# Will this change to a Trainium2 kernel pass its check?

The kernel runs 3 model parts in a row (gemma, jetmoe, whisper) on the 8 cores of one Trainium2 chip. It is written with Tile and Bass and kept as a source tree under src/, which a build step joins into one file. The check builds it, runs it in the instruction-level simulator with the race detector on, and compares the outputs with a reference. The source before the change passes.

## The change

~~~diff
--- a/src/gemma/body.py
+++ b/src/gemma/body.py
@@ -57,15 +57,16 @@
     play(k, order, STAGES, steps)
 def projection_and_norm(k):
     order = """
-        share:0:y a3 o1 a3* o1* load_up warm:4:4 residual:0 share:1:y o2 input:0 share:0:x o2* share:2:y residual:1 o3
-        input:1 share:1:x o3* share:3:y warm:4:4 residual:2
+        share:0:y a3 o1 a3* o1* load_up share:1:y warm:4:6 residual:0 o2 input:0 share:0:x o2* residual:1 o3 share:2:y
+        input:1 share:1:x o3*
     """
     play(k, order, STAGES, k.steps)
 def first_units(k):
     k.hidden_tiles()
     steps = tokens(k, s=mlp_scale) | {f"u{t}": gate_up(k, 0, t, t) for t in range(NT)}
     order = """
-        u0 input:2 share:2:x u0 residual:3 u0 s0 input:3 share:3:x load_second u1 s0* u0* u1 s1 u1 s1* u1* u2 u2 u2 s2
+        u0 share:3:y residual:2 u0 input:2 share:2:x residual:3 u0 s0 input:3 share:3:x load_second u1 s0* u0* u1 s1 u1
+        s1* u1* u2 u2 u2 s2
     """
     play(k, order, STAGES, steps)
     load_gate_up(k, 2, None)
~~~

## Review

The change reorders the step strings of projection_and_norm and first_units in src/gemma/body.py. What do the whole orders before and after these two functions hold, and where do the steps share, residual, input and warm get their definitions?

~~~text
$ cat -n src/gemma/body.py | sed -n '1,80p'
1	from src.common.exchange import open_exchange
2	from src.common.hw import ACT, DVE, P
3	from src.common.order import play, run
4	from src.common.products import keep_warm
5	from src.common.vectors import one_plus
6	from src.gemma.attention import attend
7	from src.gemma.config import KD, NT
8	from src.gemma.down import down, finish, make_gain, send_x1
9	from src.gemma.loads import (
10	    load_attention, load_down, load_first_up, load_gate_up, load_owned_gain,
11	)
12	from src.gemma.mlp import gate_up, gate_up_pipeline
13	from src.gemma.oproj import make_gains, mlp_input, mlp_scale, output_projection, residual, share
14	from src.gemma.qkv import (
15	    input_scale, input_stats, load_tables, make_mask, project_k, project_q, project_v, rotary_tables, rotate_k,
16	    transpose_x,
17	)
18	def x_on_dve(k, t):
19	    transpose_x(k, t, range(3), DVE)
20	def x_on_both(k, t):
21	    transpose_x(k, t, (0, 1), DVE)
22	    transpose_x(k, t, (2,), ACT)
23	def load_up(k):
24	    load_first_up(k, k.projected)
25	def load_second_group(k):
26	    load_gate_up(k, 1, k.last_x1T)
27	STAGES = dict(
28	    warm=keep_warm, x=x_on_dve, xx=x_on_both, stats=input_stats, scale=input_scale, rotate=rotate_k,
29	    gains=make_gains, load_up=load_up, share=share, residual=residual, input=mlp_input,
30	    load_second=load_second_group,
31	)
32	def tokens(k, **stages):
33	    return {f"{name}{t}": stage(k, t) for name, stage in stages.items() for t in range(NT)}
34	def prologue(k):
35	    received = [*k.k_raw, *k.v, *k.mixT, k.rows, *k.shares, *k.h_main, *k.h_rest]
36	    k.ex = open_exchange(k, received, 24, 6, "a")
37	    load_attention(k)
38	    k.program.rank(DVE)
39	    k.c.make_ones()
40	    load_tables(k)
41	    k.program.rank(ACT)
42	    k.c.make_zeros()
43	    keep_warm(k, 9, 7)
44	    k.c.make_identity()
45	    make_mask(k)
46	    k.ga = one_plus(k, "mid", "ga", k.ga_raw[:], [P, KD])
47	    k.c.make_identity32()
48	    play(k, "x:0 stats:0 warm:4:4 xx:1 stats:1 scale:0", STAGES)
49	def attention(k):
50	    k.steps = steps = tokens(k, q=project_q, a=attend, o=output_projection)
51	    for u in range(2):
52	        steps |= {f"k{u}": project_k(k, u), f"v{u}": project_v(k, u), f"rot{u}": rotary_tables(k, u)}
53	    order = """
54	        k0* v0* xx:2 xx:3 stats:2 stats:3 rot0 k1* rot0* rotate:0 scale:1 v1* rot1
55	        q0* rot1* q1 a0 q1* a0 q2 a1 a0* rotate:1 q2* a1 q3 q3 gains a1* a2 q3* o0 a2 a3 o0* a2*
56	    """
57	    play(k, order, STAGES, steps)
58	def projection_and_norm(k):
59	    order = """
60	        share:0:y a3 o1 a3* o1* load_up warm:4:4 residual:0 share:1:y o2 input:0 share:0:x o2* share:2:y residual:1 o3
61	        input:1 share:1:x o3* share:3:y warm:4:4 residual:2
62	    """
63	    play(k, order, STAGES, k.steps)
64	def first_units(k):
65	    k.hidden_tiles()
66	    steps = tokens(k, s=mlp_scale) | {f"u{t}": gate_up(k, 0, t, t) for t in range(NT)}
67	    order = """
68	        u0 input:2 share:2:x u0 residual:3 u0 s0 input:3 share:3:x load_second u1 s0* u0* u1 s1 u1 s1* u1* u2 u2 u2 s2
69	    """
70	    play(k, order, STAGES, steps)
71	    load_gate_up(k, 2, None)
72	    load_down(k)
73	    load_owned_gain(k)
74	    play(k, "u3 s2* u2* u3 s3 u3 s3* u3*", STAGES, steps)
75	    k.ex.settle()
76	    k.free("w0", "mix")
77	def other_units(k, between):
78	    for n in range(NT, 3 * NT):
79	        g, t = divmod(n, NT)
80	        gate_up_pipeline(k, g, t, n)
~~~

Lines 58-76 show both orders, and lines 27-31 map the stages to share, residual, mlp_input and keep_warm; share:3:y moves from projection_and_norm into first_units, after hidden_tiles. What do share, residual, mlp_input and mlp_scale in src/gemma/oproj.py allocate and send?

~~~text
$ cat -n src/gemma/oproj.py | sed -n '1,80p'
1	import concourse.bass as bass
2	from src.common.hw import ALU, BF16, DVE, P
3	from src.common.norms import rsqrt_of_parts, rsqrt_of_rows, share_row, square_sum
4	from src.common.products import accumulate, combine, scaled_sum, take_blocks, take_scaled, transpose_all
5	from src.common.vectors import TokenRow, feature_blocks, one_plus, spread
6	from src.gemma.config import COLS, EPS, ROOT_D
7	def make_gains(k):
8	    k.g_a2 = one_plus(k, "mid", "g_a2", spread(k, k.g2_raw[:], "gain_a")[:], [P, COLS])
9	    k.gm = one_plus(k, "mid", "gm", k.gm_raw[:], [P, 2])
10	    k.gr = one_plus(k, "mid", "gr", k.gr_raw[:], [16, 2])
11	def mine(k, t, n):
12	    at = 6 + "yx".index(n)
13	    return k.r[t][:, at : at + 1]
14	def share(k, t, n):
15	    if n == "x":
16	        k.ex.gather(k.shares[t][:], mine(k, t, n))
17	        return
18	    at = 32 * t
19	    k.last_row = share_row(k, mine(k, t, n), k.row[at : at + 1, :], k.rows[at : at + 8, :], k.ex)
20	def mean_share(k, values, total):
21	    square_sum(k.nc, values, total, k.junk[:, 0 : values.shape[1]], ROOT_D)
22	def output_projection(k, t):
23	    y = k.psum("y", [P, COLS], turn=t)
24	    pairs = [(k.mixT[t][:, i // 2, i % 2, :], k.wo[:, i, :]) for i in range(16)]
25	    accumulate(k.nc, y[:], pairs[:8], stop=False)
26	    yield
27	    k.projected = accumulate(k.nc, y[:], pairs[8:], start=False)
28	    mean_share(k, y[:], mine(k, t, "y"))
29	    combine(k.nc, k.yg[t][:], y[:], k.g_a2[:], ALU.mult)
30	def scale(k, t, n):
31	    if n == "y":
32	        return rsqrt_of_rows(k, "sum_y", k.rows, slice(32 * t, 32 * t + 8), k.r[t][:, 0:2], EPS)
33	    r = k.r[t][:, 2:3]
34	    rsqrt_of_parts(k.nc, r, k.shares[t][:, :, 0], EPS, k.added[t][:], k.c.minus_half[:])
35	    return r
36	def residual(k, t):
37	    r = scale(k, t, "y")
38	    scaled_sum(k.nc, k.x1[:, t, :], k.yg[t][:], r, k.x[t][:, bass.ds(k.program.rank(DVE) * COLS, COLS)])
39	    mean_share(k, k.x1[:, t, :], mine(k, t, "x"))
40	def mlp_input(k, t):
41	    nc, ident = k.nc, k.c.ident[:]
42	    main, rest = feature_blocks(k.x1[:, t, 0:256], 2), feature_blocks(k.x1[:, t, 256:288], 2)
43	    ps = k.psum("x1T", [P, 4, P], BF16)
44	    transpose_all(nc, ident, [(ps[:, j, :], main[:, j, :]) for j in range(2)])
45	    transpose_all(nc, ident, [(ps[0:16, 2 + j, :], rest[:, j, :]) for j in range(2)])
46	    a, b = k.x1T[t]
47	    take_blocks(nc, DVE, a, ps[:, 0:2, :], k.gm)
48	    k.ex.everyone(k.h_main[t][:].rearrange("p (R j) q -> p R j q", j=2), a[:], "R p j q -> S p R j q")
49	    for j in range(2):
50	        k.last_x1T = take_scaled(nc, DVE, b[:, j, :], ps[0:16, 2 + j, :], k.gr[:, j : j + 1])
51	    k.ex.gather_in_turn(k.h_rest[t][:], b[:])
52	def mlp_scale(k, t):
53	    row, r = TokenRow(k, "r2", [k.diag[:, n, :] for n in range(2)]), scale(k, t, "x")
54	    row.diagonal(r)
55	    row.remainder(r)
56	    yield
57	    row.spread()
58	    row.keep(k.r2[:, t, :], DVE)
~~~

Lines 27-31 of src/gemma/body.py name the stages, and play from src/common/order.py runs the order strings. How does play treat a bare step, a starred step and an argument such as share:3:y?

~~~text
$ cat -n src/common/order.py | sed -n '1,60p'
1	def run(steps, count=None):
2	    while count is None or count > 0:
3	        try:
4	            next(steps)
5	        except StopIteration:
6	            return
7	        if count is not None:
8	            count -= 1
9	def play(k, order, stages, steps=(), background=None):
10	    for word in order.split():
11	        name, *args = word.rstrip("*-").split(":")
12	        if name in steps:
13	            run(steps[name], None if word.endswith("*") else 1)
14	        elif background is not None and name in background.units:
15	            background.unit(name, load=not word.endswith("-"))
16	        else:
17	            stages[name](k, *(int(arg) if arg.isdigit() else arg for arg in args))
18	class Background:
19	    def __init__(self, stream, units, reads):
20	        self.stream, self.units, self.reads = stream, units, reads
21	        self.evacuate, self.pending, self.last = None, None, None
22	        self.loads, self.rate = [], 1
23	    def unit(self, name, load=True):
24	        assert self.pending not in self.reads(name), (self.pending, name)
25	        last, evacuate = self.units.pop(name)()
26	        self.settle()
27	        self.evacuate, self.pending, self.last = evacuate, name, last or self.last
28	        if self.loads and load:
29	            self.stream.behind(self.loads[: self.rate], self.last)
30	            del self.loads[: self.rate]
31	    def settle(self):
32	        if self.evacuate:
33	            self.evacuate()
34	        self.evacuate, self.pending = None, None
~~~

Line 13 of src/common/order.py advances a step once when bare and to its end when starred, so the change alters the emission order; by the diff it also drops one warm:4:4 and turns the other into warm:4:6. Lines 18-19 of src/gemma/oproj.py send share y through share_row with the rows of k.row and k.rows and set k.last_row. In src/common/norms.py, what does share_row write and send?

~~~text
$ cat -n src/common/norms.py | sed -n '1,80p'
1	from src.common.hw import ACT, AF, ALU, AX, P
2	from src.common.products import product, take
3	def square_sum(nc, values, total, junk, root=None):
4	    how = {} if root is None else dict(scale=root)
5	    return nc.scalar.activation(out=junk, in_=values, func=AF.Square, accum_out=total, **how)
6	def power(nc, out, values, minus_half):
7	    nc.gpsimd.tensor_tensor(out=out, in0=values, in1=minus_half, op=ALU.pow)
8	def rsqrt_of_parts(nc, out, parts, eps, scratch, minus_half):
9	    n = parts.shape[1]
10	    nc.vector.tensor_scalar(
11	        out=scratch[:, 1 : n + 1], in0=parts, scalar1=1.0, scalar2=eps, op0=ALU.mult, op1=ALU.add,
12	        accum_out=scratch[:, 0:1],
13	    )
14	    power(nc, out, scratch[:, 0:1], minus_half)
15	def share_row(k, column, row, rows, exchange):
16	    ps = k.psum("row", [1, P])
17	    product(k.nc, ps[:], column, k.c.ident32[:])
18	    written = take(k.nc, ACT, row, ps[:])
19	    exchange.gather_rows(rows, row)
20	    return written
21	def rsqrt_of_rows(k, use, rows, eight, out, eps):
22	    ps = k.psum(use, [P, 1])
23	    product(k.nc, ps[:], rows[eight, :], k.c.ones32[eight, 0:1])
24	    k.nc.vector.tensor_scalar_add(out[:, 0:1], ps[:], eps)
25	    power(k.nc, out[:, 1:2], out[:, 0:1], k.c.minus_half[:])
26	    return out[:, 1:2]
27	def rsqrt_by_root(nc, out, squares, width, eps, scratch):
28	    nc.scalar.activation(out=scratch, in_=squares, func=AF.Sqrt, scale=1.0 / width, bias=eps)
29	    nc.vector.reciprocal(out, scratch)
30	def rsqrt_by_exp(nc, out, variance, **eps):
31	    nc.scalar.activation(out=out, in_=variance, func=AF.Ln, scale=1.0, **eps)
32	    nc.scalar.activation(out=out, in_=out, func=AF.Exp, scale=-0.5)
33	def mean_and_variance(nc, values, out, stats, cuts):
34	    for n, (lo, hi) in enumerate(zip(cuts, cuts[1:])):
35	        last = nc.vector.bn_stats(out=stats[:, n, :], in_=values[:, lo:hi])
36	    nc.vector.bn_aggr(out=out, in_=stats)
37	    return last
38	def center_and_scale(nc, out, values, mean, rstd, parts=2):
39	    width = values.shape[1] // parts
40	    for lo in range(0, width * parts, width):
41	        nc.vector.tensor_scalar(
42	            out=out[:, lo : lo + width], in0=values[:, lo : lo + width], scalar1=mean, scalar2=rstd,
43	            op0=ALU.subtract, op1=ALU.mult,
44	        )
45	def sum_of_parts(nc, out, parts):
46	    nc.vector.tensor_reduce(out=out, in_=parts.rearrange("t r c -> t c r"), axis=AX, op=ALU.add)
47	def variance_of_sums(nc, minus_mean, mean_square, mean, variance, eps):
48	    nc.vector.tensor_scalar(out=mean, in0=minus_mean, scalar1=-1.0, scalar2=None, op0=ALU.mult)
49	    nc.vector.scalar_tensor_tensor(
50	        out=variance, in0=minus_mean, scalar=mean, in1=mean_square, op0=ALU.mult, op1=ALU.add
51	    )
52	    nc.vector.tensor_scalar(out=variance, in0=variance, scalar1=0.0, scalar2=eps, op0=ALU.max, op1=ALU.add)
~~~

Line 19 of src/gemma/oproj.py sets k.last_row and line 50 sets k.last_x1T, and line 65 of src/gemma/body.py calls k.hidden_tiles before the moved share:3:y. Where in src are last_row, last_x1T, projected, hidden_tiles and the tiles row, rows and shares set or read?

~~~text
$ grep -rnE 'last_row|last_x1T|k\.projected|hidden_tiles|\.rows\b|\.row\b|k\.shares|self\.shares|k\.yg|self\.yg|\.free\(' src
src/jetmoe/down.py:45:        nc.tensor.wait_ge(p.rows[g - 1], 2)
src/jetmoe/down.py:57:    take(k.nc, which, dst, src).then_inc(p.rows[g], 1)
src/jetmoe/body.py:81:            done(p.rows[groups[-1]], 2, k.y_send[i])
src/jetmoe/body.py:82:        done(p.rows[N_GROUPS - 1], 2, k.yw, k.c.ident, k.hid, *k.bank)
src/jetmoe/body.py:109:    k.free("hs_all")
src/jetmoe/body.py:116:    k.free(*(f"slot{i}" for i in range(k.ring.n)))
src/jetmoe/layer.py:29:        self.free("gates")
src/jetmoe/layer.py:47:        self.free("xT")
src/jetmoe/overflow.py:46:    k.free("dense", "dense_w")
src/schedule.py:35:        gemma.free("late", "rows", "sums", "pair", "got", "parts", "x1_own")
src/schedule.py:38:        moe.free("ws")
src/schedule.py:40:        gemma.free("next")
src/schedule.py:49:        moe.free(*(region for region in moe.map.regions if region not in ("near", "next")))
src/gemma/body.py:24:    load_first_up(k, k.projected)
src/gemma/body.py:26:    load_gate_up(k, 1, k.last_x1T)
src/gemma/body.py:35:    received = [*k.k_raw, *k.v, *k.mixT, k.rows, *k.shares, *k.h_main, *k.h_rest]
src/gemma/body.py:65:    k.hidden_tiles()
src/gemma/body.py:76:    k.free("w0", "mix")
src/gemma/body.py:82:            k.free("w1")
src/gemma/layer.py:63:        self.yg = [tile("w2", f"yg{t}", [P, COLS], F32) for t in range(NT)]
src/gemma/layer.py:70:        self.row, self.rows = tile("mid", "row", [P, P], F32), tile("mid", "rows", [P, P], F32)
src/gemma/layer.py:71:        self.shares = [tile("mid", f"shares{t}", [P, N_CORES, 1], F32) for t in range(NT)]
src/gemma/layer.py:83:    def hidden_tiles(self):
src/gemma/layer.py:84:        self.free("wo")
src/gemma/layer.py:87:        self.free("h2", "w2", "wr", "mid")
src/gemma/layer.py:103:        self.free("w_down", "hid")
src/gemma/loads.py:42:    k.free(f"w{g}")
src/gemma/loads.py:50:    k.free("x", "xT", "w_in")
src/gemma/oproj.py:16:        k.ex.gather(k.shares[t][:], mine(k, t, n))
src/gemma/oproj.py:19:    k.last_row = share_row(k, mine(k, t, n), k.row[at : at + 1, :], k.rows[at : at + 8, :], k.ex)
src/gemma/oproj.py:27:    k.projected = accumulate(k.nc, y[:], pairs[8:], start=False)
src/gemma/oproj.py:29:    combine(k.nc, k.yg[t][:], y[:], k.g_a2[:], ALU.mult)
src/gemma/oproj.py:32:        return rsqrt_of_rows(k, "sum_y", k.rows, slice(32 * t, 32 * t + 8), k.r[t][:, 0:2], EPS)
src/gemma/oproj.py:34:    rsqrt_of_parts(k.nc, r, k.shares[t][:, :, 0], EPS, k.added[t][:], k.c.minus_half[:])
src/gemma/oproj.py:38:    scaled_sum(k.nc, k.x1[:, t, :], k.yg[t][:], r, k.x[t][:, bass.ds(k.program.rank(DVE) * COLS, COLS)])
src/gemma/oproj.py:50:        k.last_x1T = take_scaled(nc, DVE, b[:, j, :], ps[0:16, 2 + j, :], k.gr[:, j : j + 1])
src/common/arena.py:65:        self.free(*self.regions)
src/common/program.py:28:        self.map.free(*regions)
~~~

The grep shows that hidden_tiles frees wo at line 84 of src/gemma/layer.py, and that row and rows lie in mid at line 70, freed at line 87; no reader of last_row was printed besides its writer. Where does layer.py place its tiles, and from where does it take its regions and banks?

~~~text
$ cat -n src/gemma/layer.py | sed -n '1,80p'
1	from src.common.hw import ALU, AX, BF16, DVE, F32, N_CORES, P
2	from src.common.products import take
3	from src.common.program import Layer
4	from src.gemma.config import COLS, D, FC, GROUP, HD, KD, NG, NT, OWN, T
5	from src.gemma.plan import BANKS, REGIONS
6	class Gemma(Layer):
7	    def __init__(self, program, out):
8	        super().__init__(program, "gemma", out, REGIONS, BANKS)
9	        self.w_all, self.w_main = {}, {}
10	        self.own_rows = self.nc.dram_tensor("gemma_own_rows", [T, COLS], BF16)
11	        self.spare = None
12	        self.weight_tiles()
13	        self.attention_tiles()
14	        self.mlp_tiles()
15	    def weight_tiles(self):
16	        tile = self.tile
17	        self.ga_raw = tile("mid", "ga_raw", [P, KD])
18	        self.rot_raw = tile("w1", "rot_raw", [P, 2, NT, P])
19	        self.x = [tile("x", f"x{t}", [P, D]) for t in range(NT)]
20	        self.wq = tile("w_in", "wq", [P, KD, HD])
21	        self.wk = tile("w_in", "wk", [P, KD, P])
22	        self.wv = tile("w_in", "wv", [P, KD, P])
23	        self.wo = tile("wo", "wo", [P, 16, COLS])
24	        self.g2_raw = tile("w1", "g2_raw", [1, COLS])
25	        self.g_m2_raw = tile("rows", "g_m2_raw", [P, COLS])
26	        self.gm_raw = tile("mid", "gm_raw", [P, 2])
27	        self.gr_raw = tile("mid", "gr_raw", [16, 2])
28	        self.w_rest = {
29	            name: [tile("wr", f"{name}_rest{n}", [P, 2, width]) for n, width in enumerate((GROUP, FC - GROUP))]
30	            for name in ("w_gate", "w_up")
31	        }
32	        for name in ("w_gate", "w_up"):
33	            self.keep_columns(name, 0, tile("w0", f"{name}0", [P, 16, GROUP]))
34	    def keep_columns(self, name, g, w):
35	        self.w_all[name, g], self.w_main[name, g] = w, [w[:, :, P * j : P * j + P] for j in range(3)]
36	    def attention_tiles(self):
37	        tile = self.tile
38	        self.xT = [tile("xT", f"xT{u}", [P, KD, 256]) for u in range(2)]
39	        self.mixT = [tile("mix", f"mixT{t}", [P, N_CORES, 2, P]) for t in range(NT)]
40	        self.h_main = [tile("h2", f"h_main{t}", [P, 16, P]) for t in range(NT)]
41	        self.h_rest = [tile("h2", f"h_rest{t}", [P, 2, P]) for t in range(NT)]
42	        self.cs = tile("w1", "cs", [P, 3, T])
43	        self.rot = tile("w1", "rot", [P, 2, NT, P])
44	        self.k_mine = [tile("w2", f"k_mine{u}", [P, 256]) for u in range(2)]
45	        self.v_mine = [tile("w2", f"v_mine{u}", [P, 2, P]) for u in range(2)]
46	        self.k_raw = [tile("w1", f"k_raw{u}", [P, 2, 256]) for u in range(2)]
47	        self.kT = [tile("w1", f"kT{u}", [P, 2, 256]) for u in range(2)]
48	        self.v = [tile("w1", f"v{u}", [P, 2, 2, P]) for u in range(2)]
49	        self.tmp_k = [tile("w1", f"tmp_k{i}", [P, 2, 256]) for i in range(2)]
50	        self.tmp_q = [tile("w1", f"tmp_q{i}", [P, 2, P]) for i in range(2)]
51	        self.q_raw = [tile("w1", f"q_raw{i}", [P, 2, P]) for i in range(2)]
52	        self.qT = [tile("w2", f"qT{t}", [P, 2, P]) for t in range(NT)]
53	        self.mix = [tile("w2", f"mix{t}", [P, 2, P]) for t in range(NT)]
54	        self.att = [
55	            {
56	                "th": tile("w2", f"th{i}", [P, 384], F32),
57	                "p": tile("w2", f"p{i}", [P, 384]),
58	                "pT": tile("w2", f"pT{i}", [P, 3, P]),
59	                "st": tile("mid", f"st{i}", [P, 8], F32),
60	            }
61	            for i in range(2)
62	        ]
63	        self.yg = [tile("w2", f"yg{t}", [P, COLS], F32) for t in range(NT)]
64	        self.junk = tile("late", "junk", [P, COLS])
65	        self.junk_x = tile("w2", "junk_x", [P, D])
66	        for name in ("sx", "sx_eps", "ra"):
67	            setattr(self, name, tile("mid", name, [P, NT], F32))
68	    def mlp_tiles(self):
69	        tile = self.tile
70	        self.row, self.rows = tile("mid", "row", [P, P], F32), tile("mid", "rows", [P, P], F32)
71	        self.shares = [tile("mid", f"shares{t}", [P, N_CORES, 1], F32) for t in range(NT)]
72	        self.added = [tile("mid", f"added{t}", [P, N_CORES + 1], F32) for t in range(NT)]
73	        self.r = [tile("late", f"r{t}", [P, 9], F32) for t in range(NT)]
74	        self.x1 = tile("late", "x1", [P, NT, COLS])
75	        self.x1T = [(tile("mid", f"x1T{t}", [P, 2, P]), tile("mid", f"x1r{t}", [16, 2, P])) for t in range(NT)]
76	        self.r2 = tile("mid", "r2", [P, NT, P], F32)
77	        self.diag = tile("mid", "diag", [P, 2, P])
78	        gate = tile("mid", "gate", [P, 3, P], F32)
79	        self.gu = [
80	            {"gate": gate, "gelu": tile("mid", f"gelu{i}", [P, 3, P]), "up": tile("mid", f"up{i}", [P, 3, P])}
~~~

The new order of first_units runs share:3:y and residual:2 between the first two runs of u0. Which k.h_main and k.h_rest tiles, PSUM tiles and engines does gate_up in src/gemma/mlp.py use, and where does it yield?

~~~text
$ cat -n src/gemma/mlp.py | sed -n '1,70p'
1	from src.common.hw import AF, ALU, P
2	from src.common.products import accumulate, combine
3	from src.common.sync import in_turn, section
4	from src.gemma.config import KD
5	NAMES = ("gate", "up")
6	def pairs(k, name, g, t, j):
7	    w, rest, f = k.w_main[f"w_{name}", g][j], k.w_rest[f"w_{name}"][g > 0], P * (3 * max(g - 1, 0) + j)
8	    main = [(w[:, kk, :], k.h_main[t][:, kk, :]) for kk in range(16)]
9	    return main + [(rest[:, kk, f : f + P], k.h_rest[t][:, kk, :]) for kk in range(KD - 16)]
10	def evacuation(k, ps, g, t, n):
11	    nc, b, h = k.nc, k.gu[n % 2], k.hid[t, g]
12	    r2 = k.r2[:, t : t + 1, :].to_broadcast([P, 3, P])
13	    return (
14	        lambda: combine(nc, b["gate"][:], ps["gate"][:], r2, ALU.mult),
15	        lambda: nc.scalar.activation(out=b["gelu"][:], in_=b["gate"][:], func=AF.Gelu_apprx_tanh),
16	        lambda: combine(nc, b["up"][:], ps["up"][:], r2, ALU.mult),
17	        lambda: combine(nc, h[:], b["gelu"][:], b["up"][:], ALU.mult),
18	    )
19	def gate_up(k, g, t, n):
20	    ps = {name: k.psum(name, [P, 3, P], turn=n) for name in NAMES}
21	    for j in range(3):
22	        for name in NAMES:
23	            accumulate(k.nc, ps[name][:, j, :], pairs(k, name, g, t, j))
24	        yield
25	    for step in evacuation(k, ps, g, t, n):
26	        step()
27	def gate_up_pipeline(k, g, t, n):
28	    nc = k.nc
29	    ps = {name: k.psum(name + "_pipe", [P, 3, P], turn=n) for name in NAMES}
30	    b, h = k.gu[n % 2], k.hid[t, g]
31	    pe, dve, act = k.sems.engines("pe", "dve", "act")
32	    scale_gate, gelu, scale_up, multiply = evacuation(k, ps, g, t, n)
33	    with section(k.tc, f"gate_up{n}") as done:
34	        done(pe, 2, *(k.w_all[f"w_{name}", g] for name in NAMES), *(rest[1] for rest in k.w_rest.values()), k.h_main[t], k.h_rest[t])
35	        done(dve, 1, ps["gate"])
36	        done(dve, 2, ps["up"], k.r2)
37	        done(act, 1, b["gate"])
38	        done(dve, 3, b["gelu"], b["up"], h)
39	        for name in NAMES:
40	            for j in range(3):
41	                last = accumulate(nc, ps[name][:, j, :], pairs(k, name, g, t, j))
42	            last.then_inc(pe, 1)
43	        in_turn(pe, [(nc.vector, scale_gate, dve)])
44	        in_turn(dve, [(nc.scalar, gelu, act)])
45	        in_turn(pe, [(nc.vector, scale_up, dve)], first=1)
46	        nc.vector.wait_ge(act, 1)
47	        in_turn(dve, [(nc.vector, multiply, dve)], first=1)
~~~

Line 84 of layer.py frees wo inside hidden_tiles, after which the new order still runs share:3:y and residual:2 and uses row in mid, yg in w2 and several PSUM tags. Which PSUM banks does BANKS in src/gemma/plan.py give to row, sum_y, y, x1T, gate and up?

~~~text
$ cat -n src/gemma/plan.py | sed -n '1,80p'
1	from src.common.arena import SLOT, area
2	REGIONS = dict(
3	    late=area("A", 0, 4416),
4	    rows=area("B"),
5	    mid=area("C"),
6	    x=area("D0"),
7	    xT=area("D1"),
8	    w_in=area("D2"),
9	    mix=area("D3"),
10	    wo=area("E"),
11	    h2=area("F"),
12	    wr=area("G"),
13	    w0=area("H0"),
14	    w1=area("H1"),
15	    w2=area("H2"),
16	    w_down=area("D0 D1 D2", 0, 41472),
17	    x1_own=area("D2", 15872, 2304),
18	    hid=area("E"),
19	    sums=area("C", 2 * SLOT, 1152),
20	    pair=area("H2", 0, 2304),
21	    got=area("F"),
22	    parts=area("G"),
23	    own=area("D0", 0, 4608),
24	    next=area("H2", 4736, 18432),
25	)
26	BANKS = dict(
27	    xT=(0, 1, 6), rot=7, k=2, v=3, q=(4, 5), scores=6, pT=1, mix=7,
28	    gain_a=3, row=5, y=(2, 3), sum_y=0, x1T=0, r2=6,
29	    gate=(4, 2), up=(5, 3),
30	    gate_pipe=(0, 2, 4), up_pipe=(1, 3, 5),
31	    y2=(0, 1, 2, 3, 4, 5), sum_y2=7,
32	)
~~~

Hazard one: line 29 of plan.py gives up bank 5 at turn 0 and line 28 gives row bank 5, and u0 stays unevacuated when share:3:y now takes row. Hazard two: warm on bank 6. The grep also printed src/schedule.py; under what scheduling does it run first_units?

~~~text
$ cat -n src/schedule.py | sed -n '1,60p'
1	from src.common.hw import P, POOL
2	from src.common.order import run
3	from src.gemma import body as gemma_body
4	from src.gemma.config import NT
5	from src.gemma.down import keep_own, store as store_rows
6	from src.gemma.layer import Gemma
7	from src.jetmoe import body as jetmoe_body
8	from src.jetmoe.combine import collect, store as store_moe
9	from src.jetmoe.config import D as MOE_WIDTH, TB
10	from src.jetmoe.dispatch import spare_columns
11	from src.jetmoe.layer import Jetmoe
12	from src.jetmoe.loads import load_gates, load_shared, load_shared_down
13	from src.jetmoe.route import route
14	from src.whisper import body as whisper_body
15	from src.whisper.config import D as TEXT_WIDTH, T as TEXT_TOKENS
16	from src.whisper.layer import Whisper
17	def schedule(program):
18	    with program.tc.manual_schedule():
19	        gemma = Gemma(program, program.outs[0])
20	        gemma_body.prologue(gemma)
21	        gemma_body.attention(gemma)
22	        moe = Jetmoe(program, program.outs[1], gemma.own_rows)
23	        gemma_body.projection_and_norm(gemma)
24	        gemma_body.first_units(gemma)
25	        load_gates(moe)
26	        load_shared(moe)
27	        feed(moe, range(4, 9))
28	        routing = route(moe)
29	        gemma_body.other_units(gemma, beside_units(moe, routing))
30	        gemma_body.output(gemma, beside_output(gemma, moe, routing))
31	        jetmoe_body.last_tile(moe)
32	        store_rows(gemma, NT - 1)
33	        feed(moe, (3, 11))
34	        gemma.ex_out.settle()
35	        gemma.free("late", "rows", "sums", "pair", "got", "parts", "x1_own")
36	        jetmoe_body.connect(moe, [P, TEXT_WIDTH])
37	        jetmoe_body.shared_expert(moe)
38	        moe.free("ws")
39	        feed(moe, (9, 10), [i for i in range(9, len(moe.ring.pieces)) if i != 11])
40	        gemma.free("next")
41	        moe.routed_tiles()
42	        keep_own(gemma)
43	    jetmoe_body.routed_expert(moe)
44	    text = Whisper(program, program.outs[2], moe.following[0:TEXT_TOKENS, :])
45	    with program.tc.manual_schedule():
46	        jetmoe_body.down_and_sums(moe, lambda: whisper_body.first_stages(text))
47	        gemma.map.close()
48	        moe.map.let_go()
49	        moe.free(*(region for region in moe.map.regions if region not in ("near", "next")))
50	        whisper_body.token_path(text, lambda: collect(moe), lambda: store_moe(moe))
51	def feed(moe, slots, pieces=None):
52	    moe.slots(*slots)
53	    moe.ring.feed(f"ring{slots[0]}", pieces or slots)
54	def beside_units(moe, routing):
55	    def between(n):
56	        if n == NT:
57	            moe.program.rank(POOL)
58	        elif n == 2 * NT:
59	            feed(moe, (0,))
60	            load_shared_down(moe)
~~~

Line 18 of src/schedule.py opens manual_schedule and line 24 runs first_units inside it. Whether the scheduler may move the row product past the u0 matmuls decides if a wait on bank 5 closes a cycle. Where do docs describe the order that manual_schedule keeps on an engine?

~~~text
$ grep -rnE 'manual_schedule|program order|Deadlock detected' docs
(library or docs, not printed)
~~~

The docs grep pointed to lines 184-206 of 02-tile.md. What does that page say about a pool slot whose release is written behind the instruction that needs it?

~~~text
$ cat -n docs/trainium-docs/programming-models/02-tile.md | sed -n '182,210p'
(library or docs, not printed)
~~~

The class TokenRow, used by mlp_scale, was not read; hazard two asks whether r2 on bank 6 is live at warm:4:6. Where does TokenRow in src/common take its PSUM tile?

~~~text
$ grep -rnE 'class TokenRow|psum\(|def (diagonal|remainder|spread|keep)|product\(|take\(' src/common/vectors.py
11:def spread(k, rows, use, n=P):
12:    ps = k.psum(use, [n, *rows.shape[1:]])
13:    product(k.nc, ps[:], k.c.ones[0:1, 0:n], rows)
21:    ps = k.psum(use, [P, step, n])
23:        product(k.nc, ps[:, a, :], rows[:, a::step], k.c.ident[0:n, 0:n])
25:    return cols, lambda: take(k.nc, DVE, cols[:], ps[:])
29:class TokenRow:
35:    def diagonal(self, column, which=DVE):
41:    def remainder(self, column):
44:    def spread(self):
45:        self.ps = self.k.psum(self.use, [P, self.n])
47:    def keep(self, dst, which):
48:        take(self.k.nc, which, dst, self.ps[:])
~~~

Docs line 184 says that inside a manual_schedule region each listed engine, or every engine if engines= is absent, issues its instructions as written; line 206 says that, where a pool slot wanted by one instruction is freed by nothing but an instruction written behind it on its own engine, the compile ends in a deadlock message. TokenRow takes its PSUM tile in spread, line 45 of src/common/vectors.py. The first hazard alone stops the build.

## Verdict

1. The change moves share:3:y from before first_units to just after the first run of u0, and moves a warm-up to bank 6.
2. Bank 5: gate_up (mlp.py line 20) takes up at turn 0 on bank 5 (plan.py line 29). The first u0 writes blocks j=0 and yields at line 24; the later u0 runs write j=1 and j=2, and u0* evacuates up through DVE at line 16.
3. share_row (norms.py lines 16-17) takes row, also bank 5 (plan.py line 28), and writes it on PE. Formerly every share y stood ahead of u0, so up followed row.
4. Now row's first write must wait for the last use of up. That last use needs the j=1 and j=2 matmuls on PE, written after the row product. manual_schedule (schedule.py lines 18 and 24) fixes PE in written order, so the row product waits for its own successors.
5. warm:4:6: r2 takes its PSUM tile in spread (vectors.py line 45), run by s0* after u0 starts; scores and xT, which plan.py line 27 also puts on bank 6, are written by the end of attention and likely done or PE-ordered behind a wait.
6. The build likely stops first at the cycle on bank 5.

Forecast: deadlock.

## The check

~~~text
tile_stack_gemma_jetmoe_whisper_b.py: 50 modules, 3151 lines
E   concourse.bass_interp.DeadlockException: Deadlock detected!
E   Tile gemma_row_52_2174 (needed by I-2175, InstMatmult from src/common/products.py:6) is waiting for a slot of tag 'offset=10240 bytes=2048 bufs=1 align_bytes=32' of pool 'psum' (bufs=1); all of that tag's slots are held by gemma_up_51_2137.
E   If the tiles on a line above must be live at the same time, raise bufs= for their tag or give some of them another tag.
E   If tiles on the same bytes must be live at the same time, give one of them other bytes, for example with offset= or a larger ring window.
Core 0 deadlocked waiting for tile slot gemma_row_52_2174 (space=PSUM, bytes=262144, tag=Some("offset=10240 bytes=2048 bufs=1 align_bytes=32_psum_98")) in I-2175
(cores stuck: [0]; every core's waits and its program are in check.log)
1 failed
~~~

## Finding the cause

The message names gemma_row_52 on offset 10240, bank 5, waiting while gemma_up_51 holds it. A cure may give row another bank, one on which no tile still has PE writes to come at the four share y steps. Which banks does attend in src/gemma/attention.py keep across a yield while share:0:y stands between runs of a3?

~~~text
$ cat -n src/gemma/attention.py | sed -n '1,50p'
1	from src.common.hw import ACT, AF, P
2	from src.common.products import accumulate, take, turn_into
3	from src.common.softmax import divide, exponentials, masked_row_max
4	from src.gemma.config import CAP, SCORE
5	def attend(k, t):
6	    nc = k.nc
7	    first = max(t - 2, 0)
8	    keys = list(range(first, t + 1))
9	    n = P * len(keys)
10	    s = k.psum("scores", [P, n])
11	    for u in sorted({j // 2 for j in keys}):
12	        mine = [j for j in keys if j // 2 == u]
13	        lo, hi = mine[0], mine[-1] + 1
14	        cols = slice(P * (lo % 2), P * (lo % 2) + P * (hi - lo))
15	        out = s[:, P * (lo - first) : P * (hi - first)]
16	        accumulate(nc, out, [(k.qT[t][:, h, :], k.kT[u][:, h, cols]) for h in range(2)])
17	    b = k.att[t % 2]
18	    th, p, st = b["th"][:, 0:n], b["p"][:, 0:n], b["st"]
19	    nc.scalar.activation(out=th, in_=s[:], func=AF.Tanh, scale=SCORE)
20	    mask = k.mask[:, 3 - len(keys) :, :].rearrange("p a b -> p (a b)")
21	    masked_row_max(nc, th, mask, st, CAP)
22	    exponentials(nc, p, th, st, -1.0)
23	    divide(nc, p, st)
24	    yield
25	    pT = b["pT"][:, 0 : len(keys), :]
26	    turn_into(k, pT, "pT", [p[:, P * i : P * i + P] for i in range(len(keys))])
27	    yield
28	    mix = k.psum("mix", [P, 2, P])
29	    for h in range(2):
30	        accumulate(nc, mix[:, h, :], [(k.v[j // 2][:, h, j % 2, :], pT[:, i, :]) for i, j in enumerate(keys)])
31	    take(nc, ACT, k.mix[t][:], mix[:])
32	    k.ex.gather(k.mixT[t][:], k.mix[t][:])
~~~

Where does src hold banks, and could one be held before or during first_units?

~~~text
$ grep -rnE '\.hold\(|let_go\(|BANKS = |_bank = ' src
src/jetmoe/layer.py:23:        self.bank = self.map.hold(range(N_BANKS), [P, 512])
src/jetmoe/plan.py:37:BANKS = dict(route=6, weigh=7)
src/jetmoe/plan.py:38:DOWN_BANKS = ((0, 3), (3, 3), (6, 3), (9, 3), (12, 2), (14, 2))
src/jetmoe/plan.py:39:CUT_BANKS = ({DVE: 0, ACT: 1}, {DVE: 2, ACT: 3}, {DVE: 4}, {ACT: 5})
src/jetmoe/plan.py:40:TURN_BANKS = ((6, 7), (6, 7), (0, 1), (4, 5))
src/jetmoe/plan.py:41:SUM_BANKS = ({DVE: 2, ACT: 3}, {DVE: 6, ACT: 7}, {DVE: 0}, {ACT: 1})
src/whisper/plan.py:19:BANKS = dict(
src/whisper/plan.py:26:KV_BANKS = ([2, 3, 4], [6, 7])
src/schedule.py:48:        moe.map.let_go()
src/gemma/plan.py:26:BANKS = dict(
src/common/arena.py:66:        self.let_go()
src/common/arena.py:71:    def let_go(self, *banks):
src/common/hw.py:16:N_BANKS = 8
~~~

The grep showed that TokenRow takes its tile in spread, at line 45 of vectors.py, but its uses of other PSUM tiles were not read. What do diagonal, remainder, spread and keep do in lines 1 to 50, and on which engines?

~~~text
$ cat -n src/common/vectors.py | sed -n '1,50p'
1	from src.common.hw import ACT, AF, ALU, DVE, F32, P
2	from src.common.products import accumulate, product, scaled_sum, take, take_scaled
3	def row(ap):
4	    return ap.rearrange("(o n) -> o n", o=1)
5	def runs(ap, n=None):
6	    return ap.rearrange("(p k) c -> p k c", p=P) if n is None else ap.rearrange("(p k) c -> p k c", k=n)
7	def tiles_of(ap):
8	    return ap.rearrange("(t p) c -> p t c", p=P)
9	def feature_blocks(ap, n):
10	    return ap.rearrange("p (m k) -> p k m", k=n)
11	def spread(k, rows, use, n=P):
12	    ps = k.psum(use, [n, *rows.shape[1:]])
13	    product(k.nc, ps[:], k.c.ones[0:1, 0:n], rows)
14	    return ps
15	def one_plus(k, region, name, raw, shape):
16	    gain = k.tile(region, name, shape, F32)
17	    k.nc.vector.tensor_scalar_add(gain[:], raw, 1.0)
18	    return gain
19	def feature_columns(k, region, rows, name, use, dtype, step):
20	    n = rows.shape[0]
21	    ps = k.psum(use, [P, step, n])
22	    for a in range(step):
23	        product(k.nc, ps[:, a, :], rows[:, a::step], k.c.ident[0:n, 0:n])
24	    cols = k.tile(region, name, [P, step, n], dtype)
25	    return cols, lambda: take(k.nc, DVE, cols[:], ps[:])
26	def split_high_low(nc, high_low, values):
27	    nc.vector.tensor_copy(high_low[0], values)
28	    nc.vector.tensor_tensor(out=high_low[1], in0=values, in1=high_low[0], op=ALU.subtract)
29	class TokenRow:
30	    def __init__(self, k, use, terms):
31	        self.k, self.use, self.terms = k, use, terms
32	        self.n = terms[0].shape[0]
33	        exact = len(terms) == 1
34	        self.ident, self.ones = (k.c.ident32, k.c.ones32) if exact else (k.c.ident, k.c.ones)
35	    def diagonal(self, column, which=DVE):
36	        ident = self.ident[: self.n, : self.n]
37	        if which == ACT:
38	            self.k.nc.scalar.activation(out=self.terms[0], in_=ident, func=AF.Copy, scale=column)
39	        else:
40	            take_scaled(self.k.nc, DVE, self.terms[0], ident, column)
41	    def remainder(self, column):
42	        ident = self.ident[: self.n, : self.n]
43	        scaled_sum(self.k.nc, self.terms[1], ident, column, self.terms[0], op=ALU.subtract)
44	    def spread(self):
45	        self.ps = self.k.psum(self.use, [P, self.n])
46	        accumulate(self.k.nc, self.ps[:], [(self.ones[: self.n, :], term) for term in self.terms])
47	    def keep(self, dst, which):
48	        take(self.k.nc, which, dst, self.ps[:])
~~~

The PSUM tile mix of attend crosses no yield in attention.py, so bank 7 (mix) is taken and copied inside one run; the hold at line 23 of src/jetmoe/layer.py was not followed to its caller and stays open. Does the changed order pass with row on bank 7?

The message names gemma_row_52, needed by a PE matmul, waiting for offset 10240, which gemma_up_51 holds. With 2048-byte banks this is bank 5: plan.py gives row bank 5 (line 28) and up bank 5 at turn 0 (line 29). The change placed share:3:y after the first u0. That run writes block 0 of up and yields; the bank becomes free after DVE reads up in u0*, which needs matmuls of blocks 1 and 2 written later on PE. manual_schedule keeps PE in the written order, so row waits for its own successors. Earlier, share:3:y ended before u0 took up. Bank 7 carries mix, which attend fills and copies without a yield, and attention ends before first_units.

~~~diff
--- a/src/gemma/plan.py
+++ b/src/gemma/plan.py
@@ -25,7 +25,7 @@
 )
 BANKS = dict(
     xT=(0, 1, 6), rot=7, k=2, v=3, q=(4, 5), scores=6, pT=1, mix=7,
-    gain_a=3, row=5, y=(2, 3), sum_y=0, x1T=0, r2=6,
+    gain_a=3, row=7, y=(2, 3), sum_y=0, x1T=0, r2=6,
     gate=(4, 2), up=(5, 3),
     gate_pipe=(0, 2, 4), up_pipe=(1, 3, 5),
     y2=(0, 1, 2, 3, 4, 5), sum_y2=7,
~~~

The build likely orders row on bank 7, because mix is copied by ACT before the later rows and u0 to u2 use banks 2 to 5. The check likely passes with the new order; the risk left open is the changed order of sends and their lanes, which was not worked through in full.

~~~text
tile_stack_gemma_jetmoe_whisper_b.py: 50 modules, 3151 lines
Relative error of output 0 in the simulator: 8.000e-03
Relative error of output 1 in the simulator: 9.049e-03
Relative error of output 2 in the simulator: 1.021e-02
1 passed
~~~

## Why

In src/gemma/plan.py, row had bank 5, and up has bank 5 at turn 0. The change put share:3:y in first_units after the first u0, which writes block 0 of up and yields. The row matmul then waited for up's slot, while up's last read, a DVE multiply in u0*, needs the matmuls of blocks 1 and 2, written later on the tensor engine inside manual_schedule. Tile's scheduler stopped the build: gemma_row_52 waited for the slot at offset 10240 that gemma_up_51 held. With row on bank 7 as the sole further edit, the changed order passed, which bears out the shared bank as the cause. In these runs, a row product written between the first u0 and u0* failed on up's bank, and row products held when written before the first u0 or placed on bank 7.

Read before the verdict: src/gemma/body.py:1-80, src/gemma/oproj.py:1-80, src/common/order.py:1-60, src/common/norms.py:1-80, src/gemma/layer.py:1-80, src/gemma/mlp.py:1-70, src/gemma/plan.py:1-80, src/schedule.py:1-60, docs/trainium-docs/programming-models/02-tile.md:182-210.
